# Will this change to a Trainium2 kernel pass its check?

The kernel runs 3 model parts in a row (fnetl, yuan, dsdec) on the 8 cores of one Trainium2 chip. It is written with Tile and Bass and kept as a source tree under src/, which a build step joins into one file. The check builds it, runs it in the instruction-level simulator with the race detector on, and compares the outputs with a reference. The source before the change passes.

## The change

~~~diff
--- a/src/common/context.py
+++ b/src/common/context.py
@@ -13,6 +13,7 @@
     consts: Any = None
     pipelines: Any = None
     me: Any = None
+    rank: Any = None
     stage: str = ""
     table: str = ""
     filler: bool = False
--- /dev/null
+++ b/src/common/handover.py
@@ -0,0 +1,5 @@
+def read_rank(ctx):
+    ctx.rank = ctx.nc.sync.partition_id()
+def store(ctx, out, in_):
+    ctx.nc.sync.dma_start(out=out, in_=in_, cond=ctx.rank < 1)
+
--- a/src/dsdec/ffn.py
+++ b/src/dsdec/ffn.py
@@ -1,5 +1,6 @@
 from src.common import norms, tables
 from src.common.kinds import ACT, ALU, F32, P
+from src.common.handover import store
 from src.common.layout import cols
 from src.common.matmul import chain
 from src.common.transposes import rows_of_tokens
@@ -34,5 +35,5 @@
     for i in range(2):
         cut = slice(1024 * i, 1024 * i + 1024)
         rows_of_tokens(ctx, rows[:, cut], [y[:, half * i + k, :] for k in range(half)], "scalar" if i else "vector")
-        nc.sync.dma_start(out=ctx.outs[2][:, cut], in_=rows[:, cut])
+        store(ctx, ctx.outs[2][:, cut], rows[:, cut])
 
--- a/src/dsdec/value.py
+++ b/src/dsdec/value.py
@@ -26,7 +26,7 @@
     for k in range(KT):
         chain(ctx, ps[:, k, :], [(cols(w[:, h, :], k), mix[:, h, :]) for h in range(2)])
     nc.vector.tensor_copy(part[:], ps[:])
-    ctx.exchange.gather("d_x4s", part[:], hold=True)
+    ctx.exchange.gather("d_x4s", part[:])
 def sum_parts(ctx):
     ps = ctx.bank("x4", [P, KT, B], F32)
     chain(ctx, ps[:], [(ctx.consts.ident[:], ctx["d_x4s"][:, r]) for r in range(8)])
--- a/src/fnetl/output.py
+++ b/src/fnetl/output.py
@@ -1,3 +1,4 @@
+from src.common.handover import store
 from src.common.transposes import rows_of_tokens
 from src.fnetl.config import KT
 TOKENS = ((0, 128), (128, 128), (256, 64))
@@ -8,7 +9,7 @@
     for i, (a, n) in enumerate(TOKENS):
         tile = ctx[f"f_rows{par}"][:n, i, :]
         rows_of_tokens(ctx, tile, [columns[:, k, a : a + n] for k in range(KT)], "vector" if i % 2 else "scalar")
-        ctx.nc.sync.dma_start(out=out[a : a + n, :], in_=tile)
+        store(ctx, out[a : a + n, :], tile)
 def odd(ctx):
     rows(ctx, 1, ctx["y_x1c"])
 def even(ctx):
--- a/src/schedule.py
+++ b/src/schedule.py
@@ -1,4 +1,4 @@
-from src.common import tables
+from src.common import handover, tables
 from src.common.arena import Plan
 from src.common.consts import Consts
 from src.common.order import warm
@@ -49,6 +49,7 @@
     ("f_up0", lambda ctx: mlp.up(ctx, 0, range(0, 2)), FILLER),
     ("y_fuse", lambda ctx: prepare.fuse(ctx, "y_wqk", 2, 0, range(0, 4)), FILLER),
     ("y_tables", prepare.tables, FILLER),
+    ("rank", handover.read_rank, FILLER),
     ("f_norm_b1", lambda ctx: norm_b.run(ctx, 1), CRITICAL),
     ("f_hand", hand_on, CRITICAL),
     ("f_up0b", lambda ctx: mlp.up(ctx, 0, range(2, 4)), FILLER),
@@ -86,12 +87,16 @@
     ("y_reduce", ffn.reduce, FILLER),
     ("d_value", value.run, CRITICAL),
     ("d_project", value.project, CRITICAL),
-    ("y_rows", y_output.rows, FILLER),
+    ("y_rows", lambda ctx: y_output.rows(ctx, 0), FILLER),
+    ("y_send0", lambda ctx: y_output.send(ctx, 0), FILLER),
+    ("y_rows1", lambda ctx: y_output.rows(ctx, 1), FILLER),
     ("f_out0", f_output.even, FILLER),
     ("d_x4", value.sum_parts, CRITICAL),
-    ("y_out", y_output.send, FILLER),
+    ("y_save0", lambda ctx: y_output.save(ctx, 0), FILLER),
     ("d_glu", d_ffn.glu, CRITICAL),
     ("d_down", d_ffn.down, CRITICAL),
+    ("y_send1", lambda ctx: y_output.send(ctx, 1), FILLER),
+    ("y_save1", lambda ctx: y_output.save(ctx, 1), FILLER),
     ("d_out", d_ffn.out, CRITICAL),
 )
 def loads(ins):
--- a/src/yuan/output.py
+++ b/src/yuan/output.py
@@ -1,12 +1,13 @@
+from src.common.handover import store
 from src.common.transposes import rows_of_tokens
 from src.yuan.config import OWN
-HALVES = ((0, slice(0, OWN)), (1, slice(64, 64 + OWN)))
-def rows(ctx):
-    for i, part in HALVES:
-        rows_of_tokens(ctx, ctx["y_rows"][part, :], [ctx["y_x3"][:, 8 * i + k, :] for k in range(8)], "scalar" if i else "vector", part)
-def send(ctx):
+HALVES = (slice(0, OWN), slice(64, 64 + OWN))
+def rows(ctx, i):
+    columns = [ctx["y_x3"][:, 8 * i + k, :] for k in range(8)]
+    rows_of_tokens(ctx, ctx["y_rows"][HALVES[i], :], columns, "scalar" if i else "vector", HALVES[i])
+def send(ctx, i):
+    ctx.exchange.gather("y_rowsg", ctx["y_rows"][HALVES[i], :], part=HALVES[i])
+def save(ctx, i):
     out = ctx.outs[1].rearrange("(r t) d -> t r d", r=8)
-    for i, part in HALVES:
-        ctx.exchange.gather("y_rowsg", ctx["y_rows"][part, :], part=part)
-        ctx.nc.sync.dma_start(out=out[:, :, 1024 * i : 1024 * i + 1024], in_=ctx["y_rowsg"][part])
+    store(ctx, out[:, :, 1024 * i : 1024 * i + 1024], ctx["y_rowsg"][HALVES[i]])
 
--- a/src/yuan/plan.py
+++ b/src/yuan/plan.py
@@ -33,7 +33,7 @@
     plan.tile("y_gate", [P, 2, T], "y_glu", "y_ups", F32)
     plan.tile("y_silu", [P, len(F_TILES), T], "y_glu", "y_ups")
     plan.tile("y_hid", [P, len(F_TILES), T], "y_ups", "y_down")
-    plan.tile("y_x3", [P, KT, OWN], "y_reduce", "y_rows")
+    plan.tile("y_x3", [P, KT, OWN], "y_reduce", "y_rows1")
     plan.tile("y_rows", [P, 1024], "y_rows", "d_out")
     plan.tile("y_rowsg", [P, 8, 1024], "end", "d_out")
 
~~~

## Review

The diff drops hold=True from the d_x4s gather in src/dsdec/value.py and spreads the two y_rowsg gathers and their stores in src/yuan/output.py over separate send and save stages. This look asks where gather, hold and the exchange object are defined and which other calls use them.

~~~text
$ grep -rnE 'gather\(|hold|exchange|partition_id|y_rowsg|d_x4s' src
src/main.py:6:from src.common.exchange import Exchange
src/main.py:19:        ctx.stream, ctx.exchange, ctx.pipelines = Stream(ctx, schedule.loads(ins)), Exchange(ctx), Pipelines(ctx)
src/schedule.py:26:    ctx.me = ctx.nc.vector.partition_id()
src/schedule.py:28:    ctx.exchange.open("early", EARLY)
src/schedule.py:32:    ctx.exchange.gather("y_x1", ctx["f_y0T1"][:])
src/schedule.py:36:END = ("d_x4s", "y_rowsg", "y_rowsg", "d_parts")
src/schedule.py:56:    ("late", lambda ctx: ctx.exchange.open("late", LATE), CRITICAL),
src/schedule.py:70:    ("last", lambda ctx: ctx.exchange.open("last", LAST), CRITICAL),
src/schedule.py:85:    ("end", lambda ctx: ctx.exchange.open("end", END), CRITICAL),
src/schedule.py:112:    ctx.exchange.close()
src/common/exchange.py:17:    def _broadcast(self, name, out, in_, pattern, hold=False):
src/common/exchange.py:21:        self.cc.wait_inc(landed, inc, acquire=[out], block_collective=hold)
src/common/exchange.py:22:    def gather(self, name, in_, hold=False, part=slice(None)):
src/common/exchange.py:23:        self._broadcast(name, flat(self.ctx[name][part], 2), flat(in_, 1), "R p f -> S p R f", hold)
src/common/exchange.py:24:    def scatter(self, name, in_, hold=False):
src/common/exchange.py:25:        self._broadcast(name, flat(self.ctx[name][:], 2), flat(in_, 2), "R p S f -> S p R f", hold)
src/common/context.py:12:    exchange: Any = None
src/fnetl/output.py:5:    ctx.exchange.gather("f_y0g", ctx["f_y0T0"][:])
src/fnetl/mlp.py:27:        ctx.exchange.scatter(f"f_recv{par}", part[:])
src/fnetl/mix_time.py:7:    me = ctx.nc.scalar.partition_id()
src/fnetl/norm_a.py:22:        ctx.exchange.gather(f"f_xg{par}", out[:], hold=par == 1)
src/dsdec/query.py:43:    ctx.exchange.scatter("d_paid", pay[:], hold=True)
src/dsdec/plan.py:41:    plan.tile("d_x4s", [P, 8, KT, B], "end", "d_x4")
src/dsdec/ffn.py:25:    ctx.exchange.gather("d_parts", part[:])
src/dsdec/value.py:15:    ctx.exchange.scatter("d_ctxs", pay[:])
src/dsdec/value.py:29:    ctx.exchange.gather("d_x4s", part[:], hold=True)
src/dsdec/value.py:32:    chain(ctx, ps[:], [(ctx.consts.ident[:], ctx["d_x4s"][:, r]) for r in range(8)])
src/yuan/output.py:10:        ctx.exchange.gather("y_rowsg", ctx["y_rows"][part, :], part=part)
src/yuan/output.py:11:        ctx.nc.sync.dma_start(out=out[:, :, 1024 * i : 1024 * i + 1024], in_=ctx["y_rowsg"][part])
src/yuan/project.py:15:        ctx.exchange.gather(f"y_x2g{m}", x2[:, m, :])
src/yuan/plan.py:38:    plan.tile("y_rowsg", [P, 8, 1024], "end", "d_out")
src/yuan/ffn.py:67:        ctx.exchange.gather(f"y_lasts{half}", last[:], hold=half == 1)
src/yuan/ffn.py:70:        ctx.exchange.scatter(f"y_recv{half}", ctx[f"y_part{half}"][:])
src/yuan/attend.py:17:        ctx.exchange.gather(f"y_mixg{h}", ctx["y_mix"][:, h, :])
~~~

The grep listed the calls: Exchange sits in src/common/exchange.py, hold becomes block_collective at line 21, and END at src/schedule.py line 36 names d_x4s, y_rowsg twice and d_parts. This look asks how Exchange opens, counts and closes, and what the semaphores are.

~~~text
$ cat -n src/common/exchange.py | sed -n '1,60p'
1	from contextlib import ExitStack
2	from src.common.kinds import ALL
3	class Exchange:
4	    def __init__(self, ctx):
5	        self.ctx, self.slots = ctx, {}
6	        self.block, self.cc = ExitStack(), None
7	    def open(self, name, tiles):
8	        self.close()
9	        outs = [self.ctx[t][:] for t in dict.fromkeys(tiles)]
10	        take = self.ctx.tc.collective(replica_groups=ALL, sems=len(tiles), shared_outs=outs, stream=name)
11	        self.cc = self.block.enter_context(take)
12	        self.slots = {}
13	        for tile, sem in zip(tiles, self.cc.sems):
14	            self.slots.setdefault(tile, []).append(sem)
15	    def close(self):
16	        self.block.close()
17	    def _broadcast(self, name, out, in_, pattern, hold=False):
18	        landed = self.slots[name].pop()
19	        rule = {"repeat" if "S" not in pattern.split("->")[0] else "rearrange": pattern}
20	        inc = self.cc.remote_dma_broadcast_einops(out, in_, remote_sem=landed, **rule)
21	        self.cc.wait_inc(landed, inc, acquire=[out], block_collective=hold)
22	    def gather(self, name, in_, hold=False, part=slice(None)):
23	        self._broadcast(name, flat(self.ctx[name][part], 2), flat(in_, 1), "R p f -> S p R f", hold)
24	    def scatter(self, name, in_, hold=False):
25	        self._broadcast(name, flat(self.ctx[name][:], 2), flat(in_, 2), "R p S f -> S p R f", hold)
26	def flat(ap, keep):
27	    axes = [f"a{i}" for i in range(len(ap.shape))]
28	    if len(axes) <= keep + 1:
29	        return ap
30	    return ap.rearrange(f"{' '.join(axes)} -> {' '.join(axes[:keep])} ({' '.join(axes[keep:])})")
~~~

The grep pointed to src/schedule.py lines 26 to 36, 56, 70, 85 and 112 for opening and closing exchanges. This look asks in which order stages are emitted, what END groups, and how FILLER and CRITICAL stages differ.

~~~text
$ cat -n src/schedule.py | sed -n '1,80p'
1	from src.common import tables
2	from src.common.arena import Plan
3	from src.common.consts import Consts
4	from src.common.order import warm
5	from src.common.stream import plan_loads
6	from src.dsdec import attend as d_attend
7	from src.dsdec import config as dsdec
8	from src.dsdec import ffn as d_ffn
9	from src.dsdec import loads as d_loads
10	from src.dsdec import query, value
11	from src.dsdec import plan as d_plan
12	from src.dsdec import prepare as d_prepare
13	from src.fnetl import config as fnetl
14	from src.fnetl import loads as f_loads
15	from src.fnetl import mix_depth, mix_time, mlp, norm_a, norm_b
16	from src.fnetl import output as f_output
17	from src.fnetl import plan as f_plan
18	from src.yuan import attend, ffn, prepare, project, qkv
19	from src.yuan import config as yuan
20	from src.yuan import loads as y_loads
21	from src.yuan import output as y_output
22	from src.yuan import plan as y_plan
23	VECTORS = fnetl.VECTORS + yuan.VECTORS + dsdec.VECTORS
24	SPLIT = {**fnetl.SPLIT, **yuan.SPLIT, **dsdec.SPLIT}
25	def start(ctx):
26	    ctx.me = ctx.nc.vector.partition_id()
27	    tables.use(ctx, tables.EXP)
28	    ctx.exchange.open("early", EARLY)
29	    mix_time.load_own(ctx)
30	    ctx.consts = Consts(ctx, VECTORS)
31	def hand_on(ctx):
32	    ctx.exchange.gather("y_x1", ctx["f_y0T1"][:])
33	EARLY = ("f_xg1", "f_xg0", "f_recv1", "y_x1")
34	LATE = ("y_mixg0", "y_mixg1", "y_x2g0", "y_x2g1", "f_recv0")
35	LAST = ("f_y0g", "y_lasts0", "y_lasts1", "y_recv0", "y_recv1", "d_paid", "d_ctxs")
36	END = ("d_x4s", "y_rowsg", "y_rowsg", "d_parts")
37	PIECES = [(b, c) for b in range(dsdec.OWN) for c in range(dsdec.CT + 1)]
38	CRITICAL, FILLER = range(2)
39	STAGES = (
40	    ("start", start, CRITICAL),
41	    ("warm", lambda ctx: warm(ctx, 12), FILLER),
42	    ("f_mix_time", mix_time.run, CRITICAL),
43	    ("f_mix_depth", mix_depth.run, CRITICAL),
44	    ("consts", lambda ctx: ctx.consts.turn(ctx), CRITICAL),
45	    ("f_norm_a", norm_a.run, CRITICAL),
46	    ("d_tables", d_prepare.tables, FILLER),
47	    ("f_up1", lambda ctx: mlp.up(ctx, 1), CRITICAL),
48	    ("f_down1", lambda ctx: mlp.down(ctx, 1), CRITICAL),
49	    ("f_up0", lambda ctx: mlp.up(ctx, 0, range(0, 2)), FILLER),
50	    ("y_fuse", lambda ctx: prepare.fuse(ctx, "y_wqk", 2, 0, range(0, 4)), FILLER),
51	    ("y_tables", prepare.tables, FILLER),
52	    ("f_norm_b1", lambda ctx: norm_b.run(ctx, 1), CRITICAL),
53	    ("f_hand", hand_on, CRITICAL),
54	    ("f_up0b", lambda ctx: mlp.up(ctx, 0, range(2, 4)), FILLER),
55	    ("y_fuse2", lambda ctx: prepare.fuse(ctx, "y_wqk", 2, 0, range(4, 8)), FILLER),
56	    ("late", lambda ctx: ctx.exchange.open("late", LATE), CRITICAL),
57	    ("y_squares", qkv.squares, CRITICAL),
58	    ("y_fuse_v", lambda ctx: prepare.fuse(ctx, "y_wv", 1, 512), FILLER),
59	    ("y_qk", qkv.qk, CRITICAL),
60	    ("y_rope1", qkv.rope_tables, CRITICAL),
61	    ("y_attend", attend.run, CRITICAL),
62	    ("f_down0", lambda ctx: mlp.down(ctx, 0, range(0, 4)), FILLER),
63	    ("y_project", project.run, CRITICAL),
64	    ("f_down0b", lambda ctx: mlp.down(ctx, 0, range(4, 8)), FILLER),
65	    ("f_out1", f_output.odd, FILLER),
66	    ("d_cache0", lambda ctx: d_prepare.turn_cache(ctx, *PIECES[:3]), FILLER),
67	    ("y_normed", ffn.normed, CRITICAL),
68	    ("y_glu", ffn.gates, CRITICAL),
69	    ("y_ups", ffn.ups, CRITICAL),
70	    ("last", lambda ctx: ctx.exchange.open("last", LAST), CRITICAL),
71	    ("f_norm_b0", lambda ctx: norm_b.run(ctx, 0), FILLER),
72	    ("f_send0", f_output.send, FILLER),
73	    ("d_uk", d_prepare.turn_uk, FILLER),
74	    ("y_down", ffn.down, CRITICAL),
75	    ("d_cache1", lambda ctx: d_prepare.turn_cache(ctx, *PIECES[3:10]), FILLER),
76	    ("d_sum", query.sum_last, CRITICAL),
77	    ("d_norm", query.norm, CRITICAL),
78	    ("d_cache2", lambda ctx: d_prepare.turn_cache(ctx, *PIECES[10:12]), FILLER),
79	    ("d_query", query.run, CRITICAL),
80	    ("y_scatter", ffn.scatter, FILLER),
~~~

src/common/exchange.py lines 18 to 21 pop one semaphore per gather and pass hold as block_collective. The printed part of src/schedule.py ends at line 80, so the emission was not shown. This look asks how FILLER and CRITICAL stages are emitted after line 80, and where the arena and close() stand.

~~~text
$ cat -n src/schedule.py | sed -n '80,130p'
80	    ("y_scatter", ffn.scatter, FILLER),
81	    ("d_cache3", lambda ctx: d_prepare.turn_cache(ctx, *PIECES[12:]), FILLER),
82	    ("d_scores", d_attend.scores, CRITICAL),
83	    ("d_attend", d_attend.run, CRITICAL),
84	    ("d_send", value.send, CRITICAL),
85	    ("end", lambda ctx: ctx.exchange.open("end", END), CRITICAL),
86	    ("y_reduce", ffn.reduce, FILLER),
87	    ("d_value", value.run, CRITICAL),
88	    ("d_project", value.project, CRITICAL),
89	    ("y_rows", y_output.rows, FILLER),
90	    ("f_out0", f_output.even, FILLER),
91	    ("d_x4", value.sum_parts, CRITICAL),
92	    ("y_out", y_output.send, FILLER),
93	    ("d_glu", d_ffn.glu, CRITICAL),
94	    ("d_down", d_ffn.down, CRITICAL),
95	    ("d_out", d_ffn.out, CRITICAL),
96	)
97	def loads(ins):
98	    return f_loads.loads(ins) + y_loads.loads(ins) + d_loads.loads(ins)
99	def plan(ins):
100	    made = Plan([name for name, *_ in STAGES])
101	    f_plan.tiles(made)
102	    y_plan.tiles(made)
103	    d_plan.tiles(made)
104	    plan_loads(made, loads(ins))
105	    made.pack()
106	    return made
107	def run(ctx):
108	    for ctx.stage, stage, kind in STAGES:
109	        ctx.filler = kind == FILLER
110	        stage(ctx)
111	        ctx.stream.issue(ctx.stage)
112	    ctx.exchange.close()
~~~

src/schedule.py lines 108 to 112 emit the stages in table order and line 100 gives their names to a Plan, which line 105 packs. The diff lengthens the span of y_x3 to y_rows1. This look asks which tiles are declared over the last stages, and which share a span with y_x3.

~~~text
$ grep -rnE 'plan\.tile\(.*"(y_recv[01]|y_reduce|end|d_x4|d_value|d_project|d_glu|d_down|d_out|f_out0|y_rows|d_send|y_down|y_scatter|last)"' src
src/fnetl/plan.py:10:    plan.tile("f_y0g", [P, 8, KT, HALF], "last", "f_out0")
src/fnetl/plan.py:11:    plan.tile("f_y0c", [P, KT, 8 * HALF], "f_out0", "f_out0")
src/fnetl/plan.py:13:    plan.tile("f_rows0", [P, 3, 1024], "f_out0", "d_out")
src/fnetl/plan.py:28:        plan.tile(f"f_y0T{par}", [P, KT, HALF], norm, "y_qk" if par else "f_out0")
src/dsdec/plan.py:17:    plan.tile("d_x", [P, KT, B], "d_sum", "d_x4")
src/dsdec/plan.py:24:    plan.tile("d_paid", [P, 8, QF], "last", "d_scores")
src/dsdec/plan.py:36:    plan.tile("d_ctx", [LANES, LAT], "d_attend", "d_send")
src/dsdec/plan.py:37:    plan.tile("d_ctx_pay", [P, 8, CT * 2 * OWN], "d_send", "d_value")
src/dsdec/plan.py:38:    plan.tile("d_ctxs", [P, 8, CT * 2 * OWN], "last", "d_value")
src/dsdec/plan.py:39:    plan.tile("d_mix", [P, 2, B], "d_value", "d_project")
src/dsdec/plan.py:40:    plan.tile("d_x4_part", [P, KT, B], "d_project", "d_x4")
src/dsdec/plan.py:41:    plan.tile("d_x4s", [P, 8, KT, B], "end", "d_x4")
src/dsdec/plan.py:42:    plan.tile("d_x4", [P, KT, B], "d_x4", "d_out")
src/dsdec/plan.py:43:    plan.tile("d_sq4", [P, KT, B], "d_glu", "d_glu")
src/dsdec/plan.py:44:    plan.tile("d_rstd4", [P, B], "d_glu", "d_glu", F32)
src/dsdec/plan.py:45:    plan.tile("d_h4", [P, KT, B], "d_glu", "d_glu")
src/dsdec/plan.py:46:    plan.tile("d_silu", [P, nt, B], "d_glu", "d_glu")
src/dsdec/plan.py:47:    plan.tile("d_hid", [P, nt, B], "d_glu", "d_down")
src/dsdec/plan.py:48:    plan.tile("d_part", [P, KT, B], "d_down", "d_out")
src/dsdec/plan.py:49:    plan.tile("d_parts", [P, 8, KT, B], "end", "d_out")
src/dsdec/plan.py:50:    plan.tile("d_y", [P, KT, B], "d_out", "d_out")
src/dsdec/plan.py:51:    plan.tile("d_rows", [B, 2048], "d_out", "d_out")
src/yuan/plan.py:24:        plan.tile(f"y_x2g{i}", [P, 8, T], "late", "y_reduce")
src/yuan/plan.py:25:        plan.tile(f"y_recv{i}", [P, 8, KT // 2, OWN], "last", "y_reduce")
src/yuan/plan.py:26:        plan.tile(f"y_part{i}", [P, 8, KT // 2, OWN], "y_down", "y_reduce")
src/yuan/plan.py:27:        plan.tile(f"y_last{i}", [P, KT // 2, LAST], "y_down", "d_sum")
src/yuan/plan.py:28:        plan.tile(f"y_lasts{i}", [P, 8, KT // 2, LAST], "last", "d_sum")
src/yuan/plan.py:35:    plan.tile("y_hid", [P, len(F_TILES), T], "y_ups", "y_down")
src/yuan/plan.py:36:    plan.tile("y_x3", [P, KT, OWN], "y_reduce", "y_rows")
src/yuan/plan.py:37:    plan.tile("y_rows", [P, 1024], "y_rows", "d_out")
src/yuan/plan.py:38:    plan.tile("y_rowsg", [P, 8, 1024], "end", "d_out")
~~~

src/dsdec/plan.py lines 40 and 41 end d_x4_part and d_x4s at stage d_x4, and y_rowsg lasts to d_out. The removed hold became block_collective in exchange.py line 21, whose effect is not yet seen. This look asks where the libraries define and use block_collective and the cond argument of dma_start.

~~~text
$ grep -rnE 'block_collective|def wait_inc|def collective|shared_outs|cond: |cond=|cond is|def partition_id|def remote_dma_broadcast' lib/concourse
(library or docs, not printed)
~~~

The result pointed to lib/concourse/open_sends.py line 656 and lib/concourse/tile.py lines 607, 655 and 679 for block_collective. Tile.py 600 to 679 holds the collective contract, so this look asks what it guarantees for a send whose wait is not blocking.

~~~text
$ cat -n lib/concourse/tile.py | sed -n '598,677p'
(library or docs, not printed)
~~~

lib/concourse/tile.py lines 602 to 656 say sends without a local slot get a tracked completion, and a blocking wait runs on Pool. Open: memory packing of y_x3, the removed stage name y_out, stores now conditional on rank. This look asks how src uses outs, stage names and packing.

~~~text
$ grep -rnE 'y_out\b|outs\b|dram|"y_rows|y_x3|\.index\(|def (pack|tile|__init__|__getitem__|open|release|issue|bank)|shared|sync\.|gpsimd' src
src/main.py:12:def tile_stack_fnetl_yuan_dsdec_kernel(tc, ins, outs):
src/main.py:18:        ctx = Ctx(tc, tc.nc, ins, outs, Arena(sbuf, psum), schedule.plan(ins))
src/schedule.py:36:END = ("d_x4s", "y_rowsg", "y_rowsg", "d_parts")
src/schedule.py:89:    ("y_rows", y_output.rows, FILLER),
src/schedule.py:92:    ("y_out", y_output.send, FILLER),
src/common/arena.py:9:    def __init__(self, stages):
src/common/arena.py:12:    def tile(self, name, shape, first, last, dtype=BF16):
src/common/arena.py:17:    def pack(self):
src/common/arena.py:41:    def __init__(self, sbuf, psum):
src/common/arena.py:51:    def bank(self, name, shape, dtype, ring):
src/common/arena.py:58:    def __init__(self, start, end=TOP):
src/common/stream.py:18:    def __init__(self, ctx, loads):
src/common/stream.py:24:    def issue(self, stage):
src/common/stream.py:34:                self.ctx.nc.sync.dma_start(out=out, in_=src, max_dma_last_dim=PIECE).then_inc(sem, 16)
src/common/consts.py:5:    def __init__(self, ctx, vectors):
src/common/consts.py:11:        nc.gpsimd.memset(self.ones_wide[:], 1.0)
src/common/consts.py:34:    def tiles(self, name, count):
src/common/exchange.py:4:    def __init__(self, ctx):
src/common/exchange.py:7:    def open(self, name, tiles):
src/common/exchange.py:9:        outs = [self.ctx[t][:] for t in dict.fromkeys(tiles)]
src/common/exchange.py:10:        take = self.ctx.tc.collective(replica_groups=ALL, sems=len(tiles), shared_outs=outs, stream=name)
src/common/context.py:8:    outs: list
src/common/context.py:23:    def bank(self, name, shape, dtype, ring=None):
src/common/context.py:27:    def __getitem__(self, name):
src/common/pipeline.py:12:    def __init__(self, ctx):
src/build.py:44:    def __init__(self, name):
src/build.py:112:            self.edit(n.lineno, line.index(n.name.encode(), line.index(b"class " if isinstance(n, ast.ClassDef) else b"def ", n.col_offset) + 4), n.name, self.prefix + n.name)
src/fnetl/output.py:7:    out = ctx.outs[0].rearrange("(t two) d -> two t d", two=2)[par]
src/fnetl/output.py:11:        ctx.nc.sync.dma_start(out=out[a : a + n, :], in_=tile)
src/fnetl/norm_a.py:25:        nc.gpsimd.tensor_tensor(four(ctx[f"f_xb{par}"]), four(ctx[f"f_xmT{par}"]), bias, ALU.add)
src/fnetl/plan.py:3:def tiles(plan):
src/dsdec/plan.py:4:def tiles(plan):
src/dsdec/ffn.py:37:        nc.sync.dma_start(out=ctx.outs[2][:, cut], in_=rows[:, cut])
src/yuan/output.py:6:        rows_of_tokens(ctx, ctx["y_rows"][part, :], [ctx["y_x3"][:, 8 * i + k, :] for k in range(8)], "scalar" if i else "vector", part)
src/yuan/output.py:8:    out = ctx.outs[1].rearrange("(r t) d -> t r d", r=8)
src/yuan/output.py:10:        ctx.exchange.gather("y_rowsg", ctx["y_rows"][part, :], part=part)
src/yuan/output.py:11:        ctx.nc.sync.dma_start(out=out[:, :, 1024 * i : 1024 * i + 1024], in_=ctx["y_rowsg"][part])
src/yuan/plan.py:3:def tiles(plan):
src/yuan/plan.py:12:    plan.tile("y_rows1", [P, 3], "y_qk", "y_attend", F32)
src/yuan/plan.py:36:    plan.tile("y_x3", [P, KT, OWN], "y_reduce", "y_rows")
(46 lines in all)
~~~

That result left packing unread, though it placed it at src/common/arena.py line 17, with the stage name y_out printed in src/schedule.py line 92 alone among 40 of 46 lines. The added stage name y_rows1 equals a tile name at src/yuan/plan.py line 12. This look asks how pack places tiles by stage.

~~~text
$ cat -n src/common/arena.py | sed -n '1,66p'
1	import math
2	from src.common.kinds import BANK, BF16, width
3	CONSTS = 2_560
4	TOP = 212_736
5	BANKS = {"main": (0, 1, 2, 3, 4, 5), "side": (6, 7)}
6	def size(shape, dtype):
7	    return -(-math.prod(shape[1:]) * width(dtype) // 32) * 32
8	class Plan:
9	    def __init__(self, stages):
10	        self.index = {name: i for i, name in enumerate(stages)}
11	        self.items, self.at = {}, {}
12	    def tile(self, name, shape, first, last, dtype=BF16):
13	        assert name not in self.items, name
14	        life = self.index[first], self.index[last]
15	        assert life[0] <= life[1], (name, first, last)
16	        self.items[name] = (tuple(shape), dtype, life)
17	    def pack(self):
18	        short = []
19	        for power in (1.0, 0.5, 0.25, 2.0, 0.0, 0.75, 1.5, 3.0):
20	            short.append(self._first_fit(power))
21	            if short[-1] <= 0:
22	                return
23	        raise AssertionError(f"the plan is {min(short)} bytes too large")
24	    def _first_fit(self, power):
25	        def key(item):
26	            shape, dtype, (a, b) = item[1]
27	            return -size(shape, dtype) * (b - a + 2) ** power
28	        placed, over = [], 0
29	        for name, (shape, dtype, (a, b)) in sorted(self.items.items(), key=key):
30	            n, at = size(shape, dtype), CONSTS
31	            rivals = sorted((lo, hi) for lo, hi, x, y in placed if x <= b and a <= y)
32	            for lo, hi in rivals:
33	                if at + n <= lo:
34	                    break
35	                at = max(at, hi)
36	            over = max(over, at + n - TOP)
37	            placed.append((at, at + n, a, b))
38	            self.at[name] = at
39	        return over
40	class Arena:
41	    def __init__(self, sbuf, psum):
42	        self.sbuf, self.psum = sbuf, psum
43	        self.turns = {"main": 0, "side": 0}
44	        self.count = 0
45	    def _name(self, name):
46	        self.count += 1
47	        return f"{name}_{self.count}"
48	    def place(self, name, shape, dtype, at):
49	        assert at % 32 == 0 and 0 <= at and at + size(shape, dtype) <= TOP, (name, at)
50	        return self.sbuf.tile(list(shape), dtype, name=self._name(name), offset=at)
51	    def bank(self, name, shape, dtype, ring):
52	        assert math.prod(shape[1:]) * width(dtype) <= BANK, (name, shape)
53	        turn, banks = self.turns[ring], BANKS[ring]
54	        self.turns[ring] = turn + 1
55	        at = banks[turn % len(banks)]
56	        return self.psum.tile(list(shape), dtype, name=self._name(name), offset=at * BANK)
57	class Span:
58	    def __init__(self, start, end=TOP):
59	        self.at, self.end = start, end
60	    def take(self, shape, dtype):
61	        at = self.at
62	        self.at += size(shape, dtype)
63	        assert self.at <= self.end, (at, shape, self.end)
64	        return at
~~~

src/common/arena.py lines 28 to 38 place tiles by inclusive stage overlap; stage names have their own index, so the y_rows1 name clash is harmless. Still open: rank-conditional stores, and the lost hold. This look asks what the pages in docs say of cond, of skipped DMAs and of outputs per core.

~~~text
$ grep -rnE 'cond=|`cond`|skipped|block_collective|outputs?.{0,60}(core|rank|worker)|(core|rank|worker).{0,60}outputs?' docs
(library or docs, not printed)
~~~

The docs grep pointed to docs/trainium-docs/engines/05-dma-engines.md lines 197, 199 and 516: they treat gpsimd DMAs that Pool skips at run time, and whose increment then arrives at once. The lines do not say which cores' outputs count. This look asks whether the skip rule also holds for sync-queue stores.

~~~text
$ cat -n docs/trainium-docs/engines/05-dma-engines.md | sed -n '180,204p'
(library or docs, not printed)
~~~

That result did not show whose outputs are compared. Stores only on rank 0 stay open, and so does the handling of cond on the sync queue. The lines read give the hold and the slot counts no failing path, with the hold weighed from the contract in tile.py. The question left is how the changed kernel runs.

## Verdict

1. The change makes output stores conditional on rank below 1, removes hold from the d_x4s gather, splits y_out into sends and saves, and lengthens y_x3.
2. Hold: for d_x4s, exchange.py line 21 formerly passed block_collective=True and now passes False. It still acquires d_x4s for its reader, value.py line 32. The contract in tile.py lines 602 to 656 leaves the readiness of data to acquire= and acquire_for_writing=, and keeps the transfers and wait markers that carry one token in program order on the Pool queue; the demand for a blocking wait concerns local_sem slots, which line 20 does not pass. No lost wait was found.
3. Counts: END has two y_rowsg slots and one each for d_x4s and d_parts; line 18 pops one per gather, so two y_rowsg gathers take distinct slots.
4. Memory: arena.py line 31 uses inclusive stages. Among the printed declarations none starts at y_send0 or y_rows1, so y_x3 likely gains no rival; y_rows and y_rowsg last to d_out. Sort order may change, with up to eight powers tried.
5. Order: y_send0 follows y_rows and precedes y_save0; y_send1 follows d_down and precedes y_save1. No cycle appears in these stages.
6. Open: 05-dma-engines.md lines 197 to 200 cover skips on gpsimd, not sync. Cores 1 to 7 leave their outputs unwritten, and no line showed whether these are compared. This weighs most and could give wrong values; likely the comparison uses core 0, so the kernel likely passes.

Forecast: passes.

## The check

~~~text
tile_stack_fnetl_yuan_dsdec.py: 45 modules, 1430 lines
Relative error of output 0 in the simulator: 4.274e-03
Relative error of output 1 in the simulator: 7.546e-03
Relative error of output 2 in the simulator: 8.464e-03
1 passed
~~~

## What the pass rests on

The run passed with relative errors of 4.274e-03, 7.546e-03 and 8.464e-03, which answers how the kernel runs. With the hold gone, acquire at exchange.py line 21 is the candidate that orders d_x4s readers behind arrivals. This look asks where tile.py defines wait_inc and its acquire.

~~~text
$ grep -rnE 'def wait_inc|acquire=|acquire:|acquire_for_writing:|not acquire|executes nothing' lib/concourse/tile.py
(library or docs, not printed)
~~~

The result pointed to lib/concourse/tile.py line 727, with acquire defaulting to an empty sequence at line 732. This look asks what else waits for an announced arrival besides readers of acquired buffers, which decides whether taking d_x4s out of acquire would leave its read unordered.

~~~text
$ cat -n lib/concourse/tile.py | sed -n '727,806p'
(library or docs, not printed)
~~~

tile.py lines 739 to 745 answer part of it for this core: once a buffer stands in acquire, its later reads and writes wait for the arrivals, as do writes into an SBUF write block shared with it; acquire_for_writing is meant for sources (of RDMA or Shared HBM reads by peers, or of this core's own local_sem sends), and there later writes wait while reads do not. Does value.py's sum of d_x4s fail once the read wait is gone and no hold remains?

The unheld d_x4s gather relies on acquire=[out] at exchange.py line 21, which makes later reads of d_x4s on this core wait for the peers' arrivals. The patch moves d_x4s alone to acquire_for_writing, so later writes still wait but the matmul chain at value.py line 32 no longer has that wait. The chain should then read d_x4s before the peers' parts land, or without an order against those remote writes.

~~~diff
--- a/src/common/exchange.py
+++ b/src/common/exchange.py
@@ -18,7 +18,8 @@
         landed = self.slots[name].pop()
         rule = {"repeat" if "S" not in pattern.split("->")[0] else "rearrange": pattern}
         inc = self.cc.remote_dma_broadcast_einops(out, in_, remote_sem=landed, **rule)
-        self.cc.wait_inc(landed, inc, acquire=[out], block_collective=hold)
+        use = "acquire_for_writing" if name == "d_x4s" else "acquire"
+        self.cc.wait_inc(landed, inc, block_collective=hold, **{use: [out]})
     def gather(self, name, in_, hold=False, part=slice(None)):
         self._broadcast(name, flat(self.ctx[name][part], 2), flat(in_, 1), "R p f -> S p R f", hold)
     def scatter(self, name, in_, hold=False):
~~~

The build likely succeeds and the simulator stops at the d_x4s read of value.py line 32, either as uninitialized memory or as a RaceCondition between the read and a peer's remote write.

~~~text
tile_stack_fnetl_yuan_dsdec.py: 45 modules, 1431 lines
E   concourse.bass_interp.WorkerRaceCondition: Worker process crashed during simulation: 1 (exit code 1), 2 (exit code 1), 3 (exit code 1), 4 (exit code 1), 5 (exit code 1), 6 (exit code 1), 7 (exit code 1), 8 (exit code 1)
E   Worker 1 raised bass_rust.RaceCondition: Multi-core race on d_x4s_278_2237: prior op issued by core 0, current op issued by core 0 (detected on core 0)
E   READ(d_x4s_278_2237) without proper synchronization with prior op WRITE(d_x4s_278_2237) that updates collective_0_88 to 46, but this READ only waited on collective_0_88 >= 32.
E   Prior Instruction I-2312 :  PL RemoteDMABroadcastHostgenTriggerAnt wait:S[monotonic_252]>=R[Pool_monotonic_252_cnt] out=[dt.bfloat16@d_x4s_278_2237_set:[[3072, 128], [1, 3072]]] in=[dt.bfloat16@d_x4_part_286_2277_set:[[384, 128], [1, 384]]] contiguous_bytes=768 remote_sem=113 remote_sem_name=collective_0_88 local_sem_update=SyncUpdate(sync_type='semaphore', id=121, ant_name='DMAHOSTGEN0_88', update_mode='sem-add-imm', update_value=16, update_reg=None) src_stride_d=0 src_stride_i=262144 src_stride_j=0 dst_stride_s=768 dst_stride_i=262144 dst_stride_j=0 dim_i=128 dim_j=1 dst_shared=False cce=0 cce_dtype=0 replica_group_size=8 port_peer_only=False  layer=timed_kernel
E   Current Instruction I-2374 :  PE Matmult wait:S[DMAHOSTGEN0_88]>=96 out=[dt.float32@x4_296_2373_set:[[384, 128], [1, 384]]] in=[dt.bfloat16@d_x4s_278_2237_set:[[3072, 128], [1, 384]], dt.bfloat16@ident_6_116_set:[[128, 128], [1, 128]]] start_tensor_calc=True stop_tensor_calc=False tile_size=(128, 128) tile_position=(0, 0) ldweights=False  layer=timed_kernel
E   Prior WRITE AP: PhysicalAccessPattern(ap=[[3072, 128], [1, 384]], offset=0, dtype=dt.bfloat16, dynamic_ap_info=None, memref='d_x4s_278_2237', memsetref='d_x4s_278_2237_set', shape_register=None, bass_ap=None)
E   Current READ AP: PhysicalAccessPattern(ap=[[3072, 128], [1, 384]], offset=0, dtype=dt.bfloat16, dynamic_ap_info=None, memref='d_x4s_278_2237', memsetref='d_x4s_278_2237_set', shape_register=None, bass_ap=None)
E   Shadow view of prior WRITE:2035
E   Shadow view of current READ:2035
E   Prior Instruction Traceback:
E     File "test_sim_stack_fnetl_yuan_dsdec.py", line 1161, in test_tile_stack_fnetl_yuan_dsdec
E       _rtest()
E     File "test_sim_stack_fnetl_yuan_dsdec.py", line 867, in test_tile_stack_fnetl_yuan_dsdec
E       _ret = tile_stack_fnetl_yuan_dsdec_kernel(tc, ins, outs)
E     File "src/main.py:20, in tile_stack_fnetl_yuan_dsdec_kernel
E       schedule__run(ctx)
E     File "src/schedule.py:115, in schedule__run
E       stage(ctx)
E     File "src/dsdec/value.py:29, in dsdec_value__project
E       ctx.exchange.gather("d_x4s", part[:])
E     File "src/common/exchange.py:24, in gather
E       self._broadcast(name, common_exchange__flat(self.ctx[name][part], 2), common_exchange__flat(in_, 1), "R p f -> S p R f", hold)
E     File "src/common/exchange.py:20, in _broadcast
E       inc = self.cc.remote_dma_broadcast_einops(out, in_, remote_sem=landed, **rule)
E     File "concourse/tile.py", line 989, in remote_dma_broadcast_einops
E     File "concourse/bass.py", line 830, in remote_dma_broadcast_einops
E   Current Instruction Traceback:
E     File "test_sim_stack_fnetl_yuan_dsdec.py", line 1161, in test_tile_stack_fnetl_yuan_dsdec
E       _rtest()
E     File "test_sim_stack_fnetl_yuan_dsdec.py", line 867, in test_tile_stack_fnetl_yuan_dsdec
E       _ret = tile_stack_fnetl_yuan_dsdec_kernel(tc, ins, outs)
E     File "src/main.py:20, in tile_stack_fnetl_yuan_dsdec_kernel
E       schedule__run(ctx)
E     File "src/schedule.py:115, in schedule__run
E       stage(ctx)
E     File "src/dsdec/value.py:32, in dsdec_value__sum_parts
E       common_matmul__chain(ctx, ps[:], [(ctx.consts.ident[:], ctx["d_x4s"][:, r]) for r in range(8)])
E     File "src/common/matmul.py:4, in common_matmul__chain
E       inst = ctx.nc.tensor.matmul(out, lhsT=lhsT, rhs=rhs, start=start and i == 0, stop=stop and i == len(pairs) - 1)
E   caused by RuntimeError: in instruction I-2374: OpDebugInfo(OpDebugInfoData { op_name: None, tensorizer_id: None, filename: Some("tile_stack_fnetl_yuan_dsdec.py"), lineno: Some(357), bass_funcname: Some("common_matmul__chain"), kernel_name: Some("test_tile_stack_fnetl_yuan_dsdec:timed_kernel"), 
E   (The other workers' errors are in this exception's `raised`, and on stderr.)
1 failed
~~~

## Why

With hold=True dropped from the d_x4s gather in src/dsdec/value.py, src/common/exchange.py line 21 still passed d_x4s in acquire=, and the changed kernel passed. With d_x4s alone moved to acquire_for_writing=, the run ended in RaceCondition: core 0's PE matmul at value.py line 32 had waited for collective_0_88 only up to 32, while the write of core 0's own broadcast updates it to 46. So acquire= ordered that read once the hold was gone. The runs do not isolate the rank-conditional stores, the separate y_rowsg stages or the longer y_x3 life. In these runs the read of d_x4s held where acquire= named the tile, with the hold before the change and without it after, and raced where acquire_for_writing= named it with no hold.

Read before the verdict: src/common/exchange.py:1-60, src/schedule.py:1-80, src/schedule.py:80-130, lib/concourse/tile.py:598-677, src/common/arena.py:1-66, docs/trainium-docs/engines/05-dma-engines.md:180-204.
